# Will this change to a Trainium2 kernel pass its check?

The kernel runs 3 model parts in a row (bitnet, griffin, tinyllama) on the 8 cores of one Trainium2 chip. It is written with Tile and Bass and kept as a source tree under src/, which a build step joins into one file. The check builds it, runs it in the instruction-level simulator with the race detector on, and compares the outputs with a reference. The source before the change passes.

## The change

~~~diff
--- a/src/banks.py
+++ b/src/banks.py
@@ -35,6 +35,6 @@
     "shared": (6,),
     "y2": (2,),
     "tangle": (2,),
-    "warm": (3, 0, 0, 0, 2, 3),
+    "warm": (3, 1, 0, 0, 0, 2, 3),
 }
 
--- a/src/bitnet/layer.py
+++ b/src/bitnet/layer.py
@@ -67,14 +67,15 @@
     return chunks
 def feed_forward(k, x1, handover, meanwhile):
     w = k.stream
-    rest = ffn.rest_weights(k, w["b_wg"], w["b_wu"])
-    meanwhile()
     hidden = [k.tile(f"b_hid{i}") for i in range(4)]
-    ffn.clear_rests(k, hidden)
-    keep_warm(k, 2.5)
     with exchange(k, hidden) as ex:
+        rest = ffn.rest_weights(k, w["b_wg"], w["b_wu"])
+        meanwhile()
+        ffn.clear_rests(k, hidden)
+        keep_warm(k, 2.5)
         rstd = Rstd(k, "b_n2", handover.rows, D, power=1)
         ffn.up(k, ex, hidden, handover.chunks, rstd, w["b_wg"], w["b_wu"], rest)
+    keep_warm(k, 3.0)
     w.window(IN_DOWN, hidden[1][:, 0, :])
     handover, shared = HandOver(k, ("g_sq", "g_x", "g_row", "g_rows"), 2), Shared(k, hidden, x1[2])
     for n in range(3):
--- a/src/griffin/layer.py
+++ b/src/griffin/layer.py
@@ -9,7 +9,7 @@
 def run(k, y0, handover, rates, conv, last_output, send_next):
     w, x = k.stream, [y0[:, i, :] for i in range(2)]
     u, z = ([k.tile(f"g_{n}{i}") for i in range(2)] for n in "uz")
-    keep_warm(k, 2.5)
+    keep_warm(k, 4.0)
     for tiles, engine in ((range(10), "dve"), (range(10, 16), "act")):
         branches.gain_weights(k, w["g_wu"], tiles, engine)
     branches.gain_weights(k, w["g_wy"], range(8), "act")
@@ -24,7 +24,7 @@
         gates.recurrence(k, ex, z, u, w["g_wr"], w["g_wi"], own_u, side, rates)
     w.window(IN_OUT, z[0][:, 0, 0, :])
     last_output.turn(1)
-    keep_warm(k, 2.0)
+    keep_warm(k, 5.0)
     handover = HandOver(k, ("g_sq1_", "g_x1g", "g_row1", "g_rows1"), 2)
     with exchange(k, handover.outs) as ex:
         x1 = ffn.output_projection(k, ex, handover, z, w["g_wo"], x)
@@ -34,9 +34,9 @@
     with exchange(k, hidden) as ex:
         started = ffn.start_up(k, handover.chunks, Rstd(k, "g_n2", handover.rows, D), w["g_wg"], w["g_wup"])
         ffn.finish_up(k, ex, hidden, handover.chunks, started, w["g_wup"])
-    w.window(IN_PROJECT, hidden[2][:, 0, 0, :])
+    w.window(IN_PROJECT, hidden[1][:, 0, 0, :])
     gathered = k.tile("t_x")
-    keep_warm(k, 3.0)
+    keep_warm(k, 5.0)
     with exchange(k, [gathered]) as ex:
         y = ffn.down(k, hidden, w["g_wd"], x1)
         send_next(ex, gathered, y)
~~~

## Review

The change adds one keep_warm before IN_DOWN, moves an exchange earlier, lengthens others, moves a window's gate to hidden[1], and adds a bank to "warm". Which lines of src/ define or use keep_warm, the warm banks, window and exchange?

~~~text
$ grep -rnE 'keep_warm|"warm|def window|\.window\(|exchange\(|IN_DOWN|IN_PROJECT|IN_OUT' src
src/griffin/layer.py:5:from src.common.warm import keep_warm
src/griffin/layer.py:8:from src.windows import IN_GATES, IN_OUT, IN_PROJECT, IN_UP2
src/griffin/layer.py:12:    keep_warm(k, 2.5)
src/griffin/layer.py:16:    with exchange(k, u) as ex:
src/griffin/layer.py:19:    w.window(IN_GATES, u[0][:, 0, 0, :])
src/griffin/layer.py:21:    with exchange(k, [*z, last_output.tails]) as ex:
src/griffin/layer.py:25:    w.window(IN_OUT, z[0][:, 0, 0, :])
src/griffin/layer.py:27:    keep_warm(k, 2.0)
src/griffin/layer.py:29:    with exchange(k, handover.outs) as ex:
src/griffin/layer.py:31:    w.window(IN_UP2, handover.chunks[0][:, 0, 0, :])
src/griffin/layer.py:33:    keep_warm(k, 3.0)
src/griffin/layer.py:34:    with exchange(k, hidden) as ex:
src/griffin/layer.py:37:    w.window(IN_PROJECT, hidden[2][:, 0, 0, :])
src/griffin/layer.py:39:    keep_warm(k, 3.0)
src/griffin/layer.py:40:    with exchange(k, [gathered]) as ex:
src/windows.py:1:START, AFTER_MIX, IN_UP, IN_DOWN, IN_BRANCHES, IN_GATES, IN_OUT, IN_UP2, IN_PROJECT = range(9)
src/schedule.py:11:from src.common.warm import keep_warm
src/schedule.py:45:        keep_warm(k, 5.0)
src/banks.py:38:    "warm": (3, 0, 0, 0, 2, 3),
src/common/warm.py:4:PLAN = [("warm_zeros", [P, WIDTH], BF, 0, 99)]
src/common/warm.py:6:    k.zeros = k.tile("warm_zeros")
src/common/warm.py:8:def keep_warm(k, microseconds: float):
src/common/warm.py:9:    ps = k.arena.bank("warm")
src/common/stream.py:38:    def window(self, n, after=None, sent=None):
src/common/exchange.py:53:def exchange(k, outs, gathers=None, stream=None):
src/tinyllama/layer.py:7:    with exchange(k, [mixed, *outs, every]) as ex:
src/bitnet/layer.py:11:from src.common.warm import keep_warm, prepare
src/bitnet/layer.py:12:from src.windows import AFTER_MIX, IN_BRANCHES, IN_DOWN, IN_UP, START
src/bitnet/layer.py:17:    k.stream.window(START)
src/bitnet/layer.py:43:    with exchange(k, [*last, *chunks], 4) as ex:
src/bitnet/layer.py:74:    keep_warm(k, 2.5)
src/bitnet/layer.py:75:    with exchange(k, hidden) as ex:
src/bitnet/layer.py:78:    w.window(IN_DOWN, hidden[1][:, 0, :])
src/bitnet/layer.py:82:    with exchange(k, handover.outs) as ex:
src/bitnet/layer.py:89:    w.window(IN_BRANCHES, handover.chunks[0][:, 0, 0, :])
src/bitnet/layer.py:97:    k.stream.window(AFTER_MIX, sent="b_mix_mine1")
src/bitnet/layer.py:101:    with exchange(k, handover.outs) as ex:
src/bitnet/layer.py:103:    k.stream.window(IN_UP, handover.chunks[0][:, 0, :])
~~~

The list shows six old keep_warm lines: bitnet/layer.py 74, griffin/layer.py 12, 27, 33, 39 and schedule.py 45, with "warm" at banks.py 38 and the definition in src/common/warm.py. What does banks.py give to each bank name, and in what sequence?

~~~text
$ cat -n src/banks.py | sed -n '1,45p'
1	BANKS = {
2	    "turn": (0, 1, 2, 3, 4, 5, 6),
3	    "kv": (7, 0, 1),
4	    "vt": (2, 3),
5	    "spread": (4,),
6	    "angle": (5, 6),
7	    "q": (3, 0, 7),
8	    "s": (4, 5, 6, 4, 5, 6, 0, 1),
9	    "pT": (2, 3, 4),
10	    "mix": (1, 7, 5),
11	    "own": (4, 5),
12	    "vec": (5,),
13	    "wo": (7, 0, 6),
14	    "down": (3, 4, 5),
15	    "sq": (1, 2),
16	    "tot": (1,),
17	    "rest": (2,),
18	    "gu": (3, 4, 5, 6, 7, 0),
19	    "y": (2, 3, 4),
20	    "uy": (5, 6, 7, 0),
21	    "ri": (1, 2, 3, 4),
22	    "go": (5, 6),
23	    "gd": (7, 0),
24	    "kT": (2, 3, 4),
25	    "tx": (5,),
26	    "tq": (6,),
27	    "tk": (7,),
28	    "tv": (0,),
29	    "trs": (1,),
30	    "qT": (5,),
31	    "ts": (2, 3, 4, 6),
32	    "tp": (7, 0),
33	    "tm": (1,),
34	    "two": (5,),
35	    "shared": (6,),
36	    "y2": (2,),
37	    "tangle": (2,),
38	    "warm": (3, 0, 0, 0, 2, 3),
39	}
~~~

The list placed the definition of exchange at exchange.py line 53. What does exchange wrap, and with which shared_outs and stream?

~~~text
$ cat -n src/common/exchange.py | sed -n '1,80p'
1	from contextlib import contextmanager
2	from concourse.replica_groups import get_cc_xor_peer_info
3	from concourse import mybir
4	from src.common.base import GROUP, RANKS
5	GATHER = "R p c -> S p R c"
6	GATHER_ROWS = "R p c -> S (R p) c"
7	SENDS = "sends"
8	def merged(view, kept):
9	    if len(view.shape) <= kept + 1:
10	        return view
11	    first, last = ["abc"[:kept], "xyz"[: len(view.shape) - kept]]
12	    return view.rearrange(f"{' '.join(first)} {' '.join(last)} -> {' '.join(first)} ({' '.join(last)})")
13	class Exchange:
14	    def __init__(self, k, cc):
15	        self.k, self.cc, self.used = k, cc, 0
16	    def _next(self):
17	        self.used += 1
18	        return self.cc.sems[self.used - 1]
19	    def gather(self, dst, src, pattern=GATHER):
20	        self.gather_all([(dst, src)], pattern)
21	    def gather_all(self, pairs, pattern=GATHER):
22	        sem, inc = self._next(), 0
23	        if pattern == GATHER:
24	            pairs = [(merged(dst, 2), merged(src, 1)) for dst, src in pairs]
25	        for dst, src in pairs:
26	            inc += self.cc.remote_dma_broadcast_einops(dst, src, remote_sem=sem, repeat=pattern)
27	            self.k.tc.add_to_no_dep_group(SENDS, self.cc.last_trigger.ins)
28	        self.cc.wait_inc(sem, inc, acquire=[dst for dst, _ in pairs])
29	    def to_first(self, whole, pairs):
30	        sem, pool = self._next(), [mybir.EngineType.Pool]
31	        for arm in self.k.tc.SwitchCoreId(pool):
32	            rank = arm.logical % RANKS
33	            if rank:
34	                to = get_cc_xor_peer_info(arm.logical, rank, node_id_4=arm.node_id_4)
35	                for slot, source in pairs:
36	                    self.cc.remote_dma(
37	                        slot(rank),
38	                        source,
39	                        remote_sem=sem,
40	                        pid=to.peer_pid,
41	                        routing_id=to.peer_routing_id,
42	                        dma_engine_mask=to.peer_dma_mask,
43	                    )
44	            else:
45	                self.cc.wait_entry_barrier(synchronizes=[whole])
46	                peers = (get_cc_xor_peer_info(arm.logical + r, r, node_id_4=arm.node_id_4) for r in range(1, RANKS))
47	                engines = sum(bin(peer.peer_dma_mask).count("1") for peer in peers)
48	                self.cc.wait_inc(sem, engines * len(pairs), acquire=[whole])
49	def reads_gathered(k, inst):
50	    k.tc.declare_no_dep(inst.ins, group=SENDS, reason="the arrivals cover the data")
51	    return inst
52	@contextmanager
53	def exchange(k, outs, gathers=None, stream=None):
54	    if stream is None:
55	        k.exchanges += 1
56	        stream = "ab"[k.exchanges % 2]
57	    with k.tc.collective(replica_groups=GROUP, shared_outs=[o[:] for o in outs], sems=gathers or len(outs), stream=stream) as cc:
58	        yield Exchange(k, cc)
~~~

The list showed feed_forward's old keep_warm at bitnet/layer.py line 74 and the exchange at 75. What surrounds feed_forward in bitnet/layer.py?

~~~text
$ cat -n src/bitnet/layer.py | sed -n '1,80p'
1	from src.bitnet import angles, attend, embed, ffn, qkv, wo
2	from src.bitnet.config import D, SCALE
3	from src.bitnet.shared import Shared
4	from src.bitnet.weights import load_last_head
5	from src.common.base import OP
6	from src.common.consts import Consts
7	from src.common.exchange import exchange
8	from src.common.handover import HandOver
9	from src.common.kernel import Rank
10	from src.common.norms import Rstd
11	from src.common.warm import keep_warm, prepare
12	from src.windows import AFTER_MIX, IN_BRANCHES, IN_DOWN, IN_UP, START
13	def load(k, after_input):
14	    x, gain = embed.load_input(k)
15	    after_input()
16	    k.rank = Rank(k.nc.sync)
17	    k.stream.window(START)
18	    k.rank_dve = Rank(k.nc.vector)
19	    k.consts = Consts(k)
20	    mask = attend.make_mask(k)
21	    prepare(k)
22	    table = angles.load_angles(k)
23	    k.last_head = load_last_head(k)
24	    angles.double(k, table)
25	    return x, gain, table, mask
26	def turned_input(k, x, gain):
27	    k.sums = k.tile("b_ss")
28	    embed.squares(k, x, 0, "act")
29	    embed.squares(k, x, 1, "dve")
30	    hT = embed.turn_input(k, x, gain)
31	    embed.squares(k, x, 2, "act")
32	    return hT, embed.norm(k)
33	def pair_keys_values(k, hT, rstd, table):
34	    w, vT = k.stream, k.tile("b_vT")
35	    rope = qkv.Rope(k, 0, "b_kT0", qkv.project_all(k, "kv", hT, w["b_wk"]))
36	    k.nc.scalar.copy(vT[:], qkv.project_all(k, "kv", hT, w["b_wv"]))
37	    k.scaled_sign = k.tile("b_scaled_sign")
38	    k.nc.vector.tensor_scalar(k.scaled_sign[:], k.consts.sign[:], SCALE**0.5, None, op0=OP.mult)
39	    tables = angles.turn_angles(k, table, embed.spread_norm(k, rstd))
40	    return tables, rope.finish(tables), qkv.turn_values(k, 0, vT, rstd)
41	def attention(k, hT, rstd, table, mask):
42	    w, last, chunks = k.stream, [k.tile(f"b_{n}4T") for n in "kv"], [k.tile(f"b_mix{i}") for i in range(3)]
43	    with exchange(k, [*last, *chunks], 4) as ex:
44	        tables, keys, values = pair_keys_values(k, hT, rstd, table)
45	        half_tables, k.mask, half = angles.half_tables(k, tables), attend.half_mask(k, mask), k.tile("b_hT_half")
46	        embed.take_half(k, half[:], hT)
47	        rope0 = qkv.query(k, 0, hT, w["b_wq"])
48	        share = qkv.project_all(k, "kv", hT, k.last_head, slice(0, 2 * qkv.KV_SHARE))
49	        query0 = rope0.finish(tables, k.nc.vector)
50	        qkv.send_last_head(k, ex, share, last)
51	        rows0 = attend.Rows(k, 0, attend.scores(k, 0, query0, keys))
52	        rope1 = qkv.query(k, 1, hT, w["b_wq"])
53	        rows0 = rows0.normalized()
54	        query1 = rope1.finish(tables)
55	        turned0 = attend.turn(k, 0, rows0)
56	        rope2 = qkv.query(k, 2, half, w["b_wq"])
57	        ex.gather(chunks[0][:], attend.mix(k, 0, turned0, values)[:])
58	        rows1 = attend.Rows(k, 1, attend.scores(k, 1, query1, keys))
59	        query2 = rope2.finish(half_tables)
60	        last_keys = qkv.Rope(k, 1, "b_kT1", last[0], in_psum=False).finish(tables)
61	        turned1 = attend.turn(k, 1, rows1.normalized())
62	        ex.gather(chunks[1][:], attend.mix(k, 1, turned1, values)[:])
63	        rows2 = attend.Rows(k, 2, attend.scores(k, 2, query2, last_keys))
64	        last_values = qkv.turn_values(k, 1, last[1], rstd)
65	        turned2 = attend.turn(k, 2, rows2.normalized())
66	        ex.gather(chunks[2][:].rearrange("p a (b t) -> p (a b) t", b=2), attend.mix(k, 2, turned2, last_values)[:])
67	    return chunks
68	def feed_forward(k, x1, handover, meanwhile):
69	    w = k.stream
70	    rest = ffn.rest_weights(k, w["b_wg"], w["b_wu"])
71	    meanwhile()
72	    hidden = [k.tile(f"b_hid{i}") for i in range(4)]
73	    ffn.clear_rests(k, hidden)
74	    keep_warm(k, 2.5)
75	    with exchange(k, hidden) as ex:
76	        rstd = Rstd(k, "b_n2", handover.rows, D, power=1)
77	        ffn.up(k, ex, hidden, handover.chunks, rstd, w["b_wg"], w["b_wu"], rest)
78	    w.window(IN_DOWN, hidden[1][:, 0, :])
79	    handover, shared = HandOver(k, ("g_sq", "g_x", "g_row", "g_rows"), 2), Shared(k, hidden, x1[2])
80	    for n in range(3):
~~~

Bitnet's clear_rests and meanwhile ran before the exchange of hidden; now they lie inside it. Hazards so far: clears against peers' arrivals, the added warm bank, and the earlier IN_PROJECT gate. The layer calls ffn.rest_weights, ffn.clear_rests and ffn.up in bitnet. Which parts of the hidden tiles does clear_rests write, on which engine, and which parts do the gathers in ffn.up write?

~~~text
$ cat -n src/bitnet/ffn.py | sed -n '1,80p'
1	from src.bitnet.config import OWN_HIDDEN, REST, REST_AT, REST_ROWS, T, hidden_chunks, model_chunks
2	from src.bitnet.wo import COLUMNS
3	from src.common.base import AF, OP, P
4	from src.common.gated import Job, run
5	from src.common.linear import Output
6	from src.common.stream import Weight
7	MAIN = 256
8	def rest_weights(k, wg, wu):
9	    tiles = [k.tile(f"b_wr_{i}") for i in range(5)]
10	    for tile, gate, lift in zip(tiles, wg.tiles, wu.tiles):
11	        k.nc.gpsimd.memset(tile[:, :, REST:REST_AT], 0.0)
12	        for at, source in ((0, gate), (REST_AT, lift)):
13	            k.nc.gpsimd.tensor_copy(tile[:, :, at : at + REST], source[:, :, OWN_HIDDEN - REST :])
14	    return Weight(tiles, 4)
15	def clear_rests(k, gathered):
16	    k.nc.vector.memset(gathered[3][32:REST_AT], 0.0)
17	def activate(r3):
18	    def steps(s, job, ready):
19	        nc, (a, b, c), n = s.k.nc, job.scratch, job.result.shape[0]
20	        if n == P:
21	            relu = s.signal(nc.scalar.activation(a[:], job.gate, AF.Relu), "act")
22	            s.wait(nc.scalar, relu)
23	            s.wait(nc.vector, s.signal(nc.scalar.activation(b[:], a[:], AF.Square), "act"))
24	            scaled = s.signal(nc.vector.tensor_tensor(c[:], b[:], r3[:], op=OP.mult), "dve")
25	            lift = job.lift
26	        else:
27	            s.wait(nc.scalar, *ready)
28	            copied = s.signal(nc.scalar.copy(a[:n], job.lift), "act")
29	            s.wait(nc.vector, *ready)
30	            once = s.signal(nc.vector.scalar_tensor_tensor(b[:n], job.gate, 0.0, r3[:n], op0=OP.max, op1=OP.mult), "dve")
31	            s.wait(nc.vector, once)
32	            scaled = s.signal(nc.vector.scalar_tensor_tensor(c[:n], job.gate, 0.0, b[:n], op0=OP.max, op1=OP.mult), "dve")
33	            lift, ready = a[:n], [copied]
34	        s.wait(nc.vector, *ready, scaled)
35	        return s.signal(nc.vector.tensor_tensor(job.result, lift, c[:n], op=OP.mult), "dve")
36	    return steps
37	def up(k, ex, gathered, chunks, rstd, wg, wu, wr):
38	    sources = model_chunks(chunks)
39	    every = [s for chunk in sources for s in chunk]
40	    banks = [k.arena.bank("gu") for _ in range(6)]
41	    gates, lifts = ([Output(banks[at + i][:, 0:T], w, slice(i, 3 * P, 3)) for i in range(3)] for at, w in ((0, wg), (3, wu)))
42	    for n, chunk in enumerate(sources):
43	        for gate in gates:
44	            gate.add(k, chunk, n == 2)
45	    rstd.totals()
46	    lifts[0].add(k, every[:16], False)
47	    r3 = rstd.spread()
48	    lifts[0].add(k, every[16:], True)
49	    mine = [k.tile(f"b_hid_mine{i}") for i in range(4)]
50	    scratch = [[k.tile(f"b_h_{n}{i}") for n in "abc"] for i in range(4)]
51	    jobs = [
52	        Job(gates[i].view, lifts[i], every if i else None, scratch[i], mine[i][:], mine[i], [banks[i], banks[3 + i]])
53	        for i in range(3)
54	    ]
55	    bank = k.arena.bank("rest")
56	    last = Output(bank[:REST_ROWS, 0:T], wr, slice(0, REST_ROWS))
57	    rest, lift = mine[3][:REST], last.view[REST_AT:REST_ROWS]
58	    jobs.append(Job(last.view[0:REST], last, every, scratch[3], rest, mine[3], [bank], lift))
59	    run(k, "b_up", jobs, activate(r3), [*wu.tiles, *wr.tiles, *chunks, r3])
60	    for out, source in zip(gathered[:3], mine):
61	        ex.gather(out[:], source[:])
62	    ex.gather_all([(gathered[3][0:REST, 1:9, :], rest), (gathered[3][REST_AT:REST_ROWS, 0:8, :], rest)])
63	def down(k, chunks, weights, x1, done):
64	    main, tail = k.tile("b_y_main_mine"), k.tile("b_y_tail_mine")
65	    outputs = [Output(k.arena.bank("down")[:, 0:T], weights, c) for c in COLUMNS[:2]]
66	    sources = hidden_chunks(chunks)
67	    for n in range(3):
68	        for out in outputs:
69	            out.add(k, sources[n], False)
70	    for i, out in enumerate(outputs):
71	        out.add(k, sources[3], True)
72	        k.nc.vector.tensor_tensor(main[:, i, :], out.view[:, 0:MAIN], x1[i][:, 0:MAIN], op=OP.add)
73	        done(i, main)
74	    for i, out in enumerate(outputs):
75	        k.nc.vector.tensor_tensor(tail[:, i, :], out.view[:, MAIN:], x1[i][:, MAIN:], op=OP.add)
76	    return main, tail
~~~

The exchange wraps k.tc.collective with shared_outs and a stream that alternates between a and b. Which lines of lib/concourse define collective, the entry barrier and its handling of shared_outs?

~~~text
$ grep -rnE 'def collective|entry_barrier|shared_outs' lib/concourse
(library or docs, not printed)
~~~

clear_rests zeroes rows 32 to REST_AT of hidden[3], while up gathers into rows 0 to REST and REST_AT to REST_ROWS. What are REST, REST_AT and REST_ROWS?

~~~text
$ grep -rnE 'REST\b|REST_AT|REST_ROWS|OWN_HIDDEN|^HIDDEN|^RANKS|b_hid|clear_rests|def hidden_chunks' src/bitnet
src/bitnet/config.py:12:OWN_HIDDEN = 432
src/bitnet/config.py:13:REST = 48
src/bitnet/config.py:14:REST_AT = 64
src/bitnet/config.py:15:REST_ROWS = REST_AT + REST
src/bitnet/config.py:20:def hidden_chunks(chunks):
src/bitnet/config.py:22:    return [*full, [(24 + a, chunks[3][:REST_ROWS, 2 * a + 1, :]) for a in range(4)]]
src/bitnet/layer.py:72:    hidden = [k.tile(f"b_hid{i}") for i in range(4)]
src/bitnet/layer.py:73:    ffn.clear_rests(k, hidden)
src/bitnet/shared.py:1:from src.bitnet.config import HALF, HALF_TOKENS, REST_ROWS, hidden_chunks
src/bitnet/shared.py:10:        k, half, chunk = self.k, self.k.tile(f"b_hidh{n}")[:], self.chunks[n][:]
src/bitnet/shared.py:12:            half, chunk = half[:REST_ROWS], chunk[:REST_ROWS, 1:9, :].rearrange("p (a b) t -> p a b t", b=2)[:, :, 0, :]
src/bitnet/plan.py:1:from src.bitnet.config import HALF, KV_SHARE, OWN, OWN_HIDDEN, REST_ROWS, T, TILES
src/bitnet/plan.py:8:    *[(f"b_wg_{i}", [P, 4, OWN_HIDDEN], BF, 0, 4) for i in range(5)],
src/bitnet/plan.py:9:    *[(f"b_wu_{i}", [P, 4, OWN_HIDDEN], BF, 0, 4) for i in range(5)],
src/bitnet/plan.py:10:    *[(f"b_wr_{i}", [P, 4, REST_ROWS], BF, 3, 4) for i in range(5)],
src/bitnet/plan.py:66:    *[(f"b_hid_mine{i}", [P, T], BF, 4, 5) for i in range(4)],
src/bitnet/plan.py:67:    *[(f"b_hid{i}", [P, 8, T], BF, 4, 5) for i in THREE],
src/bitnet/plan.py:68:    ("b_hid3", [P, 9, T], BF, 4, 5),
src/bitnet/plan.py:69:    *[(f"b_hidh{i}", [P, 8, HALF], BF, 5, 13) for i in THREE],
src/bitnet/plan.py:70:    ("b_hidh3", [P, 4, HALF], BF, 5, 13),
src/bitnet/weights.py:1:from src.bitnet.config import KV_SHARE, OWN_HIDDEN, REST, REST_AT, SHARED, TILES, TWO
src/bitnet/weights.py:34:                    rows = w.rearrange("(r q) c -> r q c", q=OWN_HIDDEN)[:, 0 : 3 * P, :]
src/bitnet/weights.py:38:            k.nc.gpsimd.memset(tile[32:REST_AT], 0.0)
src/bitnet/weights.py:42:                    rows = w.rearrange("(a b q) c -> b q a c", b=2, q=OWN_HIDDEN)[b, 3 * P :]
src/bitnet/weights.py:43:                    out.append((tile[b * REST_AT : b * REST_AT + REST, :, at : at + w.shape[1]], rows))
src/bitnet/ffn.py:1:from src.bitnet.config import OWN_HIDDEN, REST, REST_AT, REST_ROWS, T, hidden_chunks, model_chunks
src/bitnet/ffn.py:11:        k.nc.gpsimd.memset(tile[:, :, REST:REST_AT], 0.0)
src/bitnet/ffn.py:12:        for at, source in ((0, gate), (REST_AT, lift)):
src/bitnet/ffn.py:13:            k.nc.gpsimd.tensor_copy(tile[:, :, at : at + REST], source[:, :, OWN_HIDDEN - REST :])
src/bitnet/ffn.py:15:def clear_rests(k, gathered):
src/bitnet/ffn.py:16:    k.nc.vector.memset(gathered[3][32:REST_AT], 0.0)
src/bitnet/ffn.py:49:    mine = [k.tile(f"b_hid_mine{i}") for i in range(4)]
src/bitnet/ffn.py:56:    last = Output(bank[:REST_ROWS, 0:T], wr, slice(0, REST_ROWS))
src/bitnet/ffn.py:57:    rest, lift = mine[3][:REST], last.view[REST_AT:REST_ROWS]
src/bitnet/ffn.py:58:    jobs.append(Job(last.view[0:REST], last, every, scratch[3], rest, mine[3], [bank], lift))
src/bitnet/ffn.py:62:    ex.gather_all([(gathered[3][0:REST, 1:9, :], rest), (gathered[3][REST_AT:REST_ROWS, 0:8, :], rest)])
~~~

REST is 48 and REST_AT is 64, so the clear of rows 32 to 63 overlaps gathered rows 32 to 47 in slots 1 to 8. The first library list pointed to tile.py near lines 692 and 938. Which lines of tile.py define collective or _collective_alloc, and which carry the access list of shared_outs?

~~~text
$ grep -rnE 'def (collective|_collective[a-z_]*|_open_collective|_entry[a-z_]*)\(|\*shared_outs|shared_outs:|release.*shared_outs|writes=.*shared' lib/concourse/tile.py
(library or docs, not printed)
~~~

The grep pointed to tile.py line 2324 for _collective_alloc and line 2429, where the shared tensors of both kinds are joined. Does the entry signal go out at the opening, and which earlier accesses to shared_outs does it wait for?

~~~text
$ cat -n lib/concourse/tile.py | sed -n '2415,2494p'
(library or docs, not printed)
~~~

Unless the group is a pair of HBM siblings, the first entry signal, traced on gpsimd at the opening, carries the shared tensors in release=, so likely only earlier accesses are covered there. For the clear inside the exchange, which documentation lines treat local writes to shared_outs after the entry signal?

~~~text
$ grep -rnE 'shared_outs|entry barrier|ready signal|before the (collective|signal)|inside the (collective|body)' docs
(library or docs, not printed)
~~~

The pages pointed to 02-tile.md line 87, which asks that the tile be listed with the signal permitting other cores' writes, through release= (for nc.gpsimd.remote_sem_update also synchronizes=), or in the collective's shared_outs; nothing there addresses later local writes. The bank added to "warm" is 1, shared with "tot" and "sq" in banks.py. In norms.py, which bank does Rstd take, and does r3 from spread lie in SBUF or PSUM?

~~~text
$ grep -rnE 'def |k\.tile|bank\(|half\(|tile_critical|return|nc\.' src/common/norms.py
4:def rstd_columns(k, out, sums, width, power=0):
6:    nc.vector.tensor_scalar(out, sums, 1.0 / width, EPS, op0=OP.mult, op1=OP.add)
7:    nc.gpsimd.tensor_tensor(out, out, k.consts.powers[:n, power, 0:count], op=OP.pow)
8:def spread(k, out, columns, tokens, diagonal, ps=None):
10:    ps = k.arena.bank("spread") if ps is None else ps
12:        nc.vector.tensor_scalar(diagonal[:n, t0 : t0 + n], k.consts.ident32[:n, :n], columns[:n, t : t + 1], None, op0=OP.mult)
14:        nc.tensor.matmul(ps[:, t0 : t0 + n], k.consts.ones32[:n, :], diagonal[:n, t0 : t0 + n], start=True, stop=True)
15:    nc.scalar.copy(out, ps[:, 0:tokens])
16:def squares_row(k, row, squares):
19:    ps = k.arena.bank("sq")
21:        nc.tensor.matmul(ps[0:1, 0:total], weight, view, start=i == 0, stop=i == len(full) - 1)
22:    nc.vector.tensor_copy(row[:], ps[0:1, 0:total])
24:        ps, n = k.arena.bank("sq"), view.shape[1]
25:        nc.tensor.matmul(ps[0:1, 0:n], weight, view, start=True, stop=True)
27:        nc.vector.tensor_tensor(row[:, at], row[:, at], ps[0:1, 0:n], op=OP.add)
29:    def __init__(self, k, prefix, rows, width, power=0):
32:    def totals(self):
34:        self.bank = k.arena.bank("tot")
37:            total = k.nc.tensor.matmul(ps[:n, t : t + 1], self.rows[:, t0 : t0 + n], k.consts.ones8[:], start=True, stop=True)
39:        self.columns = k.tile(self.prefix + "_cols")
45:    def spread(self):
47:        out = k.tile(self.prefix + "_r")
48:        spread(k, out[:], self.columns, self.tokens, k.tile(self.prefix + "_diag"), self.bank[:, 64 : 64 + self.tokens])
49:        return out
50:def rstd_plan(prefix, tokens, born, dies):
51:    return [
~~~

The norms lines show that Rstd.totals takes "tot", which is bank 1. An earlier grep pointed to 02-tile.md line 87. What happens to a tile's local user traced behind the releasing signal?

~~~text
$ cat -n docs/trainium-docs/programming-models/02-tile.md | sed -n '78,98p'
(library or docs, not printed)
~~~

02-tile.md lines 85 to 87 count peers' writes among the users that Tile does not see, want their tile listed with the signal or in shared_outs, and say that the simulator may show a race where a wait for such a user is missing; they do not say what follows a later local write. One remaining question is whether the moved clear of hidden[3] races with the peers' gathers.

## Verdict

1. The change opens the exchange of hidden before rest_weights, meanwhile and clear_rests, adds a keep_warm, lengthens others and gates IN_PROJECT on hidden[1].
2. Main hazard: ffn.py line 16 clears hidden[3] rows 32 to 63 on nc.vector. Line 62 gathers into rows 0 to 47 (REST is 48, config.py line 13), slots 1 to 8. Rows 32 to 47 are written by both.
3. Before, the clear preceded the opening, whose first signal on gpsimd carries release=shared_aps (tile.py lines 2482 to 2487), so peers wrote after the clear. Now the clear follows that signal. A peer's gather waits for the signal, and no line read orders it behind this core's clear. The lines read show no refusal. Likely late in time or not, the pair is unordered.
4. Banks: BANKS["warm"] inserts 1 second, matching the new second use; the others keep 3, 0, 0, 0, 2, 3. Rstd.spread copies its bank to an SBUF tile (norms.py lines 15 and 47 to 49). The wait between holders of bank 1 was not opened: open, low weight.
5. IN_PROJECT: the gather order in griffin's finish_up and the window's loads were not read: open, low weight.
6. The clear weighs most: a data race.

Forecast: data race.

## The check

~~~text
tile_stack_bitnet_griffin_tinyllama.py: 51 modules, 1856 lines
E   concourse.bass_interp.WorkerRaceCondition: Worker process crashed during simulation: 2 (exit code 1), 5 (exit code -15), 8 (exit code 1)
E   Worker 2 raised bass_rust.RaceCondition: Multi-core race on b_hid3_939: prior op issued by core 1, current op issued by core 7 (detected on core 1)
E   WRITE(b_hid3_939) without proper synchronization with prior op WRITE(b_hid3_939) which is core 1 DVE instruction #100, but this WRITE is only synchronized with core 1 DVE instructions through #88.
E   Prior Instruction I-984 : DVE Memset wait:S[DMAHOSTGEN3_88]>=48 out=[dt.uint32@b_hid3_939_set+46080:[[1440, 32], [1, 1440]]] mode=Const constant=0  update:S[DVE_88]++1 layer=timed_kernel
E   Current Instruction I-1222 :  PL RemoteDMABroadcastHostgenTriggerAnt wait:S[Activation_88]>=49 out=[dt.bfloat16@b_hid3_939_set+320:[[2880, 48], [1, 2560]]] in=[dt.bfloat16@b_hid_mine3_1102_set:[[320, 48], [1, 320]]] contiguous_bytes=640 remote_sem=128 remote_sem_name=collective_3_88 local_sem_update=SyncUpdate(sync_type='semaphore', id=158, ant_name='DMAHOSTGEN3_88', update_mode='sem-add-imm', update_value=16, update_reg=None) src_stride_d=0 src_stride_i=262144 src_stride_j=0 dst_stride_s=640 dst_stride_i=262144 dst_stride_j=0 dim_i=48 dim_j=1 dst_shared=False cce=0 cce_dtype=0 replica_group_size=8 port_peer_only=False  layer=timed_kernel
E   Prior WRITE AP: PhysicalAccessPattern(ap=[[1440, 32], [1, 1440]], offset=46080, dtype=dt.uint32, dynamic_ap_info=None, memref='b_hid3_939', memsetref='b_hid3_939_set', shape_register=None, bass_ap=None)
E   Current WRITE AP: PhysicalAccessPattern(ap=[[2880, 48], [1, 320]], offset=2560, dtype=dt.bfloat16, dynamic_ap_info=None, memref='b_hid3_939', memsetref='b_hid3_939_set', shape_register=None, bass_ap=None)
E   Shadow view of prior WRITE:807
E   Shadow view of current WRITE:1055
E   Prior Instruction Traceback:
E     File "test_sim_stack_bitnet_griffin_tinyllama.py", line 1161, in test_tile_stack_bitnet_griffin_tinyllama
E       _rtest()
E     File "test_sim_stack_bitnet_griffin_tinyllama.py", line 867, in test_tile_stack_bitnet_griffin_tinyllama
E       _ret = tile_stack_bitnet_griffin_tinyllama_kernel(tc, ins, outs)
E     File "src/main.py:5, in tile_stack_bitnet_griffin_tinyllama_kernel
E       schedule__run(tc, ins, outs)
E     File "src/schedule.py:54, in schedule__run
E       schedule__layers(k)
E     File "src/schedule.py:33, in schedule__layers
E       y0, tail, handover, shared = bitnet_layer__run(k, after_input, before_up)
E     File "src/bitnet/layer.py:105, in bitnet_layer__run
E       return bitnet_layer__feed_forward(k, x1, handover, meanwhile)
E     File "src/bitnet/layer.py:74, in bitnet_layer__feed_forward
E       bitnet_ffn__clear_rests(k, hidden)
E     File "src/bitnet/ffn.py:16, in bitnet_ffn__clear_rests
E       k.nc.vector.memset(gathered[3][32:bitnet_config__REST_AT], 0.0)
E   Current Instruction Traceback:
E     File "test_sim_stack_bitnet_griffin_tinyllama.py", line 1161, in test_tile_stack_bitnet_griffin_tinyllama
E       _rtest()
E     File "test_sim_stack_bitnet_griffin_tinyllama.py", line 867, in test_tile_stack_bitnet_griffin_tinyllama
E       _ret = tile_stack_bitnet_griffin_tinyllama_kernel(tc, ins, outs)
E     File "src/main.py:5, in tile_stack_bitnet_griffin_tinyllama_kernel
E       schedule__run(tc, ins, outs)
E     File "src/schedule.py:54, in schedule__run
E       schedule__layers(k)
E     File "src/schedule.py:33, in schedule__layers
E       y0, tail, handover, shared = bitnet_layer__run(k, after_input, before_up)
E     File "src/bitnet/layer.py:105, in bitnet_layer__run
E       return bitnet_layer__feed_forward(k, x1, handover, meanwhile)
E     File "src/bitnet/layer.py:77, in bitnet_layer__feed_forward
...
E       trigger = self.tc.nc.gpsimd.remote_dma_broadcast_einops(
E     File "concourse/bass.py", line 830, in remote_dma_broadcast_einops
E   (The other workers' errors are in this exception's `raised`, and on stderr.)
1 failed
~~~

## Finding the cause

The output answered that the moved clear does race: core 7's gather meets core 1's Memset on b_hid3, DVE instruction 100 against a synchronization through 88. Does the kernel pass once the clear stands ahead of the opening and everything else stays as changed?

The race detector names b_hid3: the DVE Memset of core 1 (ffn.py line 16, called from bitnet/layer.py line 74) is instruction 100, while core 7's RemoteDMABroadcast into it is synchronized only with core 1's DVE through 88. The Memset covers 32 rows from row 32 and the send 48 rows from row 0, so rows 32 to 47 are common. exchange opens tc.collective, whose first signal releases shared_outs on gpsimd (tile.py lines 2482 to 2487), and a peer may send after all signals. The change moved ffn.clear_rests(k, hidden) from before the with statement into its body, so the signal no longer waits for the Memset. With the clear ahead of the opening, the Memset is an earlier user of the tile that the release covers.

~~~diff
--- a/src/bitnet/layer.py
+++ b/src/bitnet/layer.py
@@ -68,10 +68,10 @@
 def feed_forward(k, x1, handover, meanwhile):
     w = k.stream
     hidden = [k.tile(f"b_hid{i}") for i in range(4)]
+    ffn.clear_rests(k, hidden)
     with exchange(k, hidden) as ex:
         rest = ffn.rest_weights(k, w["b_wg"], w["b_wu"])
         meanwhile()
-        ffn.clear_rests(k, hidden)
         keep_warm(k, 2.5)
         rstd = Rstd(k, "b_n2", handover.rows, D, power=1)
         ffn.up(k, ex, hidden, handover.chunks, rstd, w["b_wg"], w["b_wu"], rest)
~~~

The kernel likely passes: the entry signal of the exchange of hidden then waits for the Memset on b_hid3, and peers' gathers follow that signal. The part least covered by lines read is the new keep_warm on bank 1 and the IN_PROJECT gate on hidden[1].

~~~text
tile_stack_bitnet_griffin_tinyllama.py: 51 modules, 1856 lines
Relative error of output 0 in the simulator: 5.014e-03
Relative error of output 1 in the simulator: 6.483e-03
Relative error of output 2 in the simulator: 6.536e-03
1 passed
~~~

The fix was run again with one part left out at a time (lines of the changed kernel):
- src/bitnet/layer.py:71: needed; without it: E   concourse.bass_interp.WorkerFailure: Worker process crashed during simulation: 1 (exit code 1), 2 (exit code 1), 3 (exit code 1), 4 (exit code 1), 5 (exit code 1), 6 (exit code 1), 7 (exit code 1)
- src/bitnet/layer.py:74: needed; without it: E   concourse.bass_interp.WorkerRaceCondition: Worker process crashed during simulation: 1 (exit code 1), 3 (exit code 1), 4 (exit code 1), 5 (exit code 1), 6 (exit code 1), 7 (exit code 1)

## Why

In src/bitnet/ffn.py, clear_rests zeroes rows 32 to 63 of b_hid3 with a DVE Memset, and up gathers into rows 0 to 47, so rows 32 to 47 have two writers. The change traced the clear inside the exchange of hidden, behind the first gpsimd entry signal, which carries the shared tensors in release= (lib/concourse/tile.py, except for HBM pairs; this group has 8 cores). The race detector reported core 7's send against core 1's Memset: DVE instruction 100, synchronized only through 88. The version that passed differs from the changed kernel only in the clear's place, so the runs isolate it. To carry away: in these runs, the clear of b_hid3 traced inside the exchange of hidden raced with a peer's gather; with the clear traced only ahead of its opening, the kernel passed.

Read before the verdict: src/banks.py:1-45, src/common/exchange.py:1-80, src/bitnet/layer.py:1-80, src/bitnet/ffn.py:1-80, lib/concourse/tile.py:2415-2494, docs/trainium-docs/programming-models/02-tile.md:78-98.
